# Will this change to a Trainium2 kernel pass its check?

The kernel runs 4 model parts in a row (moonenc, mixerb, ret350, qwenmoe) on the 8 cores of one Trainium2 chip. It is written with Tile and Bass and kept as a source tree under src/, which a build step joins into one file. The check builds it, runs it in the instruction-level simulator with the race detector on, and compares the outputs with a reference. The source before the change passes.

## The change

~~~diff
--- a/src/common/fold.py
+++ b/src/common/fold.py
@@ -5,8 +5,9 @@
         g = gain[:, c : c + 1]
         if c < again:
             other = chunks + c
-            nc.scalar.activation(work, raw[:, other, :], ACT.Copy, scale=gain[:, other : other + 1])
-            nc.vector.scalar_tensor_tensor(w[:, c, :], raw[:, c, :], g, work, op0=ALU.mult, op1=ALU.add)
+            part = work[c % len(work)]
+            nc.scalar.activation(part, raw[:, other, :], ACT.Copy, scale=gain[:, other : other + 1])
+            nc.vector.scalar_tensor_tensor(w[:, c, :], raw[:, c, :], g, part, op0=ALU.mult, op1=ALU.add)
         else:
             nc.vector.tensor_scalar(w[:, c, :], raw[:, c, :], g, None, op0=ALU.mult)
         yield
--- a/src/common/rank0.py
+++ b/src/common/rank0.py
@@ -1,6 +1,32 @@
+from concourse.libnrt import ArmIdentity
+from concourse.replica_groups import get_dma_mask_from_physical
+from src.common.base import CORES, ENGINE
 from src.common.tokens import block_rows, every_row
+NODE = 128
+HOME = {ArmIdentity(i, n=NODE).logical: ArmIdentity(i, n=NODE).pa for i in range(NODE)}
+def route(arm):
+    rank = arm.logical % CORES
+    home = HOME[arm.logical - rank]
+    return rank, home, get_dma_mask_from_physical(arm.pa.phys, home.phys)
+def send(k, slots, mine, every):
+    cc, arrived = k.exchange.cc, k.exchange.free.pop(0)
+    masks = [route(ArmIdentity(i, n=NODE))[2] for i in range(NODE) if ArmIdentity(i, n=NODE).logical in range(1, CORES)]
+    total = sum(m.bit_count() for m in masks)
+    for arm in k.tc.SwitchCoreId([ENGINE.Pool], n=NODE):
+        rank, home, mask = route(arm)
+        if rank:
+            cc.remote_dma(slots[rank], mine, remote_sem=arrived, pid=home.pnc, routing_id=home.rid, dma_engine_mask=mask)
+        else:
+            cc.wait_inc(arrived, total, acquire=[every])
+def on_rank0(k, engines, emit):
+    for arm in k.tc.SwitchCoreId(engines, n=NODE):
+        if arm.logical % CORES == 0:
+            emit()
 def store_rows(k, out, every, mine, first_token, blocks):
-    k.exchange.gather(every, mine, "R p f -> S p R f")
-    for m in range(blocks):
-        k.nc.sync.dma_start(out=every_row(out, m, first_token).rearrange("r a n -> a r n"), in_=every[block_rows(m)])
+    def emit():
+        for m in range(blocks):
+            rows = every_row(out, m, first_token)
+            k.nc.sync.dma_start(out=rows[1:], in_=every[1:, block_rows(m)])
+            k.nc.sync.dma_start(out=rows[0], in_=mine[block_rows(m)])
+    on_rank0(k, [ENGINE.SP], emit)
 
--- a/src/common/stream.py
+++ b/src/common/stream.py
@@ -1,7 +1,7 @@
 from dataclasses import dataclass
 from concourse import mybir
 RING = 6
-DESCRIPTOR = 1024
+DESCRIPTOR = 256
 DMA_INC = 16
 @dataclass(frozen=True)
 class Load:
@@ -9,6 +9,10 @@
     index: tuple
     src: object
     cut: bool = False
+def columns(buf, src, first=slice(None)):
+    n = src.shape[2]
+    parts = [(slice(None), first, slice(a, min(a + DESCRIPTOR, n))) for a in range(0, n, DESCRIPTOR)]
+    return [Load(buf, part, src[part]) for part in parts]
 @dataclass(frozen=True)
 class Group:
     stage: str
--- a/src/mixerb/plan.py
+++ b/src/mixerb/plan.py
@@ -1,11 +1,11 @@
 from src.common.arena import Buf
 from src.common.base import BF16, F32
 from src.common.norms import SCRATCH
-from src.common.stream import Group, Load
+from src.common.stream import Group, Load, columns
 from src.common.tokens import BLOCKS, ROWS, every_row
 from src.mixerb.config import C_HID, CC, HC, KC, PER_CORE, T_HID, TC, TOKENS, WIDTH
 STAGES = ["mx.norm", "mx.tok", "mx.chan"]
-SMALL, UP, DOWN = "m0.out", "m0.out", ("m1.attn", "m1.out")
+SMALL, UP, DOWN = "m0.out", ("m1.attn", "m1.out"), ("m1.out", "mx.chan")
 def bufs():
     return [
         Buf("mx.x", (ROWS, WIDTH), F32, "mx.norm", "mx.chan"),
@@ -19,7 +19,7 @@
         Buf("mx.btu", (1, T_HID), BF16, SMALL, "mx.tok"),
         Buf("mx.wtd", (128, TC, TOKENS), BF16, SMALL, "mx.norm"),
         Buf("mx.wtdp", (128, TC, 8, ROWS), BF16, "m1.qkv", "mx.tok"),
-        Buf("mx.btd16", (ROWS, 1), BF16, "setup", "m1.qkv"),
+        Buf("mx.btd16", (ROWS, 1), BF16, "m1.qkv", "m1.qkv"),
         Buf("mx.btd", (ROWS, 1), F32, "m1.qkv", "mx.chan"),
         Buf("mx.thidT", (128, TC, PER_CORE), BF16, "mx.tok", "mx.tok"),
         Buf("mx.tm", (ROWS, 8, PER_CORE), BF16, "mx.tok", "mx.chan"),
@@ -29,7 +29,7 @@
         Buf("mx.hn", (ROWS, WIDTH), BF16, "mx.chan", "mx.chan"),
         Buf("mx.hT", (128, KC, ROWS), BF16, "mx.chan", "mx.chan"),
         Buf("mx.xT", (128, CC, ROWS), F32, "mx.chan", "mx.chan"),
-        Buf("mx.wup", (128, KC, C_HID), BF16, UP, "mx.chan"),
+        Buf("mx.wup", (128, KC, C_HID), BF16, UP[0], "mx.chan"),
         Buf("mx.wdown", (128, HC, WIDTH), BF16, DOWN[0], "mx.chan"),
         Buf("mx.wide", (128, 2, 512 // ROWS, ROWS), F32, "mx.chan", "mx.chan"),
         Buf("mx.hidT", (128, HC, ROWS), BF16, "mx.chan", "mx.chan"),
@@ -39,8 +39,8 @@
     whole = (slice(None),)
     cols = lambda v: v.rearrange("(p c) -> p c", c=KC)
     up, down = g("w_c0up").rearrange("(p c) n -> p c n", c=KC), g("w_c0down").rearrange("(c p) n -> p c n", p=128)
-    half = lambda i: (slice(None), slice(None), slice(C_HID // 2 * i, C_HID // 2 * (i + 1)))
-    some = lambda i: (slice(None), slice(HC // 2 * i, HC // 2 * (i + 1)))
+    half = lambda n, i: slice(n // 2 * i, n // 2 * (i + 1))
+    ups = [Load("mx.wup", (slice(None), half(KC, i)), up[:, half(KC, i)], True) for i in range(2)]
     small = [
         Load("mx.gt", whole, g("g_t0").partition_broadcast(ROWS)),
         Load("mx.bt", whole, g("b_t0").partition_broadcast(ROWS)),
@@ -52,7 +52,7 @@
         Group(SMALL, [Load("mx.wtd", whole, g("w_td0").rearrange("(c p) n -> p c n", p=128))]),
         Group(SMALL, small),
         Group(SMALL, [Load("mx.wtu", (slice(None), m), every_row(g("w_tu0"), m)) for m in range(BLOCKS)]),
-        Group(UP, [Load("mx.wup", half(i), up[half(i)]) for i in range(2)]),
-        *(Group(DOWN[i], [Load("mx.wdown", some(i), down[some(i)])]) for i in range(2)),
+        *(Group(UP[i], [ups[i]]) for i in range(2)),
+        *(Group(DOWN[i], columns("mx.wdown", down, half(HC, i))) for i in range(2)),
     ]
 
--- a/src/mixerb/start.py
+++ b/src/mixerb/start.py
@@ -1,7 +1,7 @@
 from src.common.base import CORES
 from src.common.tokens import PLACES, block_rows, own_rows
-def load_rows(k, pid):
-    for rows, part in own_rows(k.ins["mixerb_b_td0"].unsqueeze(1), pid):
+def load_rows(k):
+    for rows, part in own_rows(k.ins["mixerb_b_td0"].unsqueeze(1), k.nc.scalar.partition_id()):
         k.nc.scalar.dma_start(out=k.buf("mx.btd16")[rows], in_=part)
 def reorder(k):
     nc = k.nc
--- a/src/moonenc/plan.py
+++ b/src/moonenc/plan.py
@@ -17,11 +17,12 @@
     ]
     for i in range(LAYERS):
         p, meet = f"m{i}.", ("setup", "m0.attn")[i]
-        start, late = ("setup", "m0.attn")[i], ("setup", "m0.out")[i]
+        up = ("setup", "m0.out")[i]
+        start, late = ("setup", "m0.attn")[i], ("m0.attn", "m0.out")[i]
         out += [
             Buf(p + "wqkv", (KP, 3, KC, WIDTH), BF16, start, p + "qkv"),
             Buf(p + "wo", (KP, KC, WIDTH), BF16, start, p + "out"),
-            Buf(p + "wup", (KP + 1, KC, HIDDEN), BF16, start, p + "mlp"),
+            Buf(p + "wup", (KP + 1, KC, HIDDEN), BF16, up, p + "mlp"),
             Buf(p + "wdown", (128, HC, WIDTH), BF16, late, p + "mlp"),
             Buf(p + "bdown", (1, WIDTH), BF16, late, p + "mlp"),
             Buf(p + "ga", (KP, KC), BF16, start, p + "qkv"),
@@ -53,13 +54,13 @@
     tables = [Load("m." + n, (slice(None), m), every_row(ins["moonenc_" + n], m)) for n in ("cos", "sin") for m in range(BLOCKS)]
     out = []
     for i in range(LAYERS):
-        p, s, late = f"m{i}.", ("setup", "m0.attn")[i], ("setup", "m0.out")[i]
+        p, s, late = f"m{i}.", ("setup", "m0.attn")[i], ("m0.attn", "m0.out")[i]
         qkv = [Load(p + "wqkv", (slice(None), j), rows(g(n, i)), True) for j, n in ((1, "w_k"), (2, "w_v"), (0, "w_q"))]
         out += [
             Group(s, [Load(p + "ga", whole, gain(g("g_a", i)))] + qkv),
             *([Group(s, tables)] if i == 0 else []),
             Group(s, [Load(p + "wo", whole, rows(g("w_o", i)), True), Load(p + "gm", whole, gain(g("g_m", i)))]),
-            Group(s, [Load(p + "wup", (slice(0, KP),), rows(g("w_up", i)), True), Load(p + "wup", (slice(KP, KP + 1), KC - 1), g("b_up", i).unsqueeze(0))]),
+            Group(("setup", "m0.out")[i], [Load(p + "wup", (slice(0, KP),), rows(g("w_up", i)), True), Load(p + "wup", (slice(KP, KP + 1), KC - 1), g("b_up", i).unsqueeze(0))]),
             Group(late, [Load(p + "wdown", whole, g("w_down", i).rearrange("(c p) n -> p c n", p=128)), Load(p + "bdown", whole, g("b_down", i).unsqueeze(0))]),
         ]
     return out
--- a/src/moonenc/start.py
+++ b/src/moonenc/start.py
@@ -1,9 +1,13 @@
 from src.common.rope import pair_tables
 from src.common.tokens import own_rows
 from src.moonenc.config import HEAD, KP, LAYERS, VPAD
-def load_rows(k, pid):
-    for rows, part in own_rows(k.ins["moonenc_x"], pid):
-        k.nc.scalar.dma_start(out=k.buf("m.x16")[rows], in_=part)
+def load_rows(k):
+    nc = k.nc
+    queues = [(nc.scalar, nc.scalar.partition_id()), (nc.sync, nc.sync.partition_id())]
+    loads = [list(own_rows(k.ins["moonenc_x"], pid)) for _, pid in queues]
+    for m in range(len(loads[0])):
+        rows, part = loads[m % 2][m]
+        queues[m % 2][0].dma_start(out=k.buf("m.x16")[rows], in_=part)
 def pads(k):
     for i in range(LAYERS):
         p = f"m{i}."
--- a/src/qwenmoe/norm.py
+++ b/src/qwenmoe/norm.py
@@ -9,8 +9,8 @@
     rms_columns(k, r[:], sq[:], 0, 6, EPS)
     pairs = lambda v: v.rearrange("p c (h a) -> p c h a", h=2)
     spread = r[:].rearrange("p (h a) -> p h a", h=2).unsqueeze(1).to_broadcast([128, KC, 2, 16])
-    nc.vector.tensor_tensor(mine[:].rearrange("p (a h) c -> p c h a", h=2), pairs(x), spread, op=ALU.mult)
-    k.exchange.gather(k.buf("qw.hT")[:].rearrange("p (r t) c -> p r (t c)", t=ROWS), mine[:].rearrange("p t c -> p (t c)"), "R p f -> S p R f")
+    nc.vector.tensor_tensor(mine[:].rearrange("p c (a h) -> p c h a", h=2), pairs(x), spread, op=ALU.mult)
+    k.exchange.gather(k.buf("qw.hT")[:].rearrange("p r c t -> p r (c t)"), mine[:].rearrange("p c t -> p (c t)"), "R p f -> S p R f")
     k.warm(12, 7)
 def residual(k):
     nc, x2 = k.nc, k.buf("qw.x2")
--- a/src/qwenmoe/out_proj.py
+++ b/src/qwenmoe/out_proj.py
@@ -1,4 +1,5 @@
-from src.common.base import ALU, CORES, F32
+from src.common import rank0
+from src.common.base import ALU, CORES, ENGINE, F32
 from src.common.matmul import accumulate
 from src.common.tokens import BLOCK
 from src.qwenmoe.config import BLOCKS, COLS, OC
@@ -9,8 +10,14 @@
         pairs = [(mix[:, c // 2, c % 2, u::BLOCKS], k.buf("qw.wo")[:, c, :]) for c in range(OC)]
         accumulate(nc, ps[:], pairs)
         nc.vector.tensor_tensor(y[:, u], k.buf("qw.xcols")[:, u], ps[:], op=ALU.add)
-    k.exchange.gather(every[:].rearrange("p r u c -> p r (u c)"), y[:].rearrange("p u c -> p (u c)"), "R p f -> S p R f")
+    rank0.send(k, every[:].rearrange("p r f -> r p f"), y[:].rearrange("p u c -> p (u c)"), every[:])
+    own = every[:, 0, :].rearrange("p (u c) -> p u c", u=BLOCKS)
+    nc.gpsimd.tensor_copy(own, y[:])
+def store(k):
+    every = k.buf("qw.yall")[:].rearrange("p s (u c) -> u p s c", u=BLOCKS)
     out = k.outs[3].rearrange("(r a u) (s c) -> u (r a) s c", r=CORES, a=BLOCK, s=CORES)
-    for u in range(BLOCKS):
-        nc.sync.dma_start(out=out[u], in_=every[:, :, u, :])
+    def emit():
+        for u, queue in enumerate((k.nc.sync, k.nc.scalar)):
+            queue.dma_start(out=out[u], in_=every[u])
+    rank0.on_rank0(k, [ENGINE.SP, ENGINE.Activation], emit)
 
--- a/src/qwenmoe/plan.py
+++ b/src/qwenmoe/plan.py
@@ -5,7 +5,7 @@
 STAGES = ["qw.norm", "qw.qkv", "qw.attn", "qw.out"]
 SHARD = ("core_a", "core_b", "hbm")
 SHARDS = {f"qwenmoe_w_{n}": (None, SHARD) for n in "qkvo"} | {f"qwenmoe_b_{n}": (SHARD,) for n in "qkv"}
-LOAD, FOLD, OUT = "mx.chan", "rt.mlp", "rt.mlp"
+LOAD, FOLD, OUT = "rt.qkvg", "rt.mlp", "rt.out"
 def bufs():
     return [
         Buf("qw.raw", (128, 2 * KC, 3 * COLS), BF16, LOAD, FOLD),
@@ -13,13 +13,14 @@
         Buf("qw.w", (128, KC, 3 * COLS), BF16, FOLD, "qw.qkv"),
         Buf("qw.b", (1, 3 * COLS), BF16, LOAD, "qw.qkv"),
         Buf("qw.wo", (128, OC, COLS), BF16, OUT, "qw.out"),
-        Buf("qw.tables", (128, 2, 2, 64), BF16, LOAD, "rt.norm"),
-        Buf("qw.turns", (128, 2, TOKENS), BF16, "rt.norm", "qw.qkv"),
+        Buf("qw.tables", (128, 2, 2, 64), BF16, LOAD, "rt.out"),
+        Buf("qw.turns", (128, 2, TOKENS), BF16, "rt.out", "qw.qkv"),
         Buf("qw.mask", (128, 128), BF16, "rt.norm", "qw.attn"),
         Buf("qw.sq", (128, KC, ROWS), BF16, "qw.norm", "qw.norm"),
         Buf("qw.r", (128, ROWS), F32, "qw.norm", "qw.norm"),
-        Buf("qw.hTm", (128, ROWS, KC), BF16, "qw.norm", "qw.qkv"),
-        Buf("qw.hT", (128, CORES * ROWS, KC), BF16, "rt.core", "qw.qkv"),
+        Buf("qw.hTm", (128, KC, ROWS), BF16, "qw.norm", "qw.qkv"),
+        Buf("qw.hT", (128, CORES, KC, ROWS), BF16, "rt.core", "qw.qkv"),
+        Buf("qw.hV", (128, KC, TOKENS), BF16, "qw.qkv", "qw.qkv"),
         Buf("qw.x2", (ROWS, WIDTH), BF16, "qw.qkv", "qw.attn"),
         Buf("qw.xcols", (128, BLOCKS, COLS), BF16, "rt.core", "qw.out"),
         Buf("qw.work", (128, 4, TOKENS), F32, "qw.qkv", "qw.qkv"),
@@ -33,7 +34,7 @@
         Buf("qw.mixT", (128, HEADS, TOKENS), BF16, "qw.attn", "qw.out"),
         Buf("qw.mixall", (128, CORES, HEADS, TOKENS), BF16, "rt.core", "qw.out"),
         Buf("qw.y", (128, BLOCKS, COLS), BF16, "qw.out", "qw.out"),
-        Buf("qw.yall", (128, CORES, BLOCKS, COLS), BF16, "rt.core", "end"),
+        Buf("qw.yall", (128, CORES, BLOCKS * COLS), BF16, "rt.core", "end"),
     ]
 def groups(ins):
     g = lambda name: ins["qwenmoe_" + name]
--- a/src/qwenmoe/qkv.py
+++ b/src/qwenmoe/qkv.py
@@ -1,4 +1,4 @@
-from src.common.base import F32
+from src.common.base import CORES, F32
 from src.common.matmul import accumulate
 from src.common.rope import turn
 from src.qwenmoe.config import COLS, HEAD, HEADS, KC, TOKENS
@@ -10,14 +10,16 @@
         for s in range(2):
             for h in range(HEADS):
                 cols = slice(COLS * j + HEAD * h + 64 * s, COLS * j + HEAD * h + 64 * (s + 1))
-                done = accumulate(nc, ps[64 * h : 64 * (h + 1), s, :], [(b[:, cols], ones[0:1, 0:TOKENS])] + [(w[:, c, cols], hT[:, :, c]) for c in range(KC)])
+                done = accumulate(nc, ps[64 * h : 64 * (h + 1), s, :], [(b[:, cols], ones[0:1, 0:TOKENS])] + [(w[:, c, cols], hT[:, :, c, :]) for c in range(KC)])
                 if (j, s, h) == (1, 0, 0):
                     k.stream.gate(done[1])
         out, work = k.buf(f"qw.{n}T"), k.buf("qw.work")
         turn(nc, (out[:, 0], out[:, 1]), (ps[:, 0], ps[:, 1]), cos, sin, [work[:, i] for i in range(4)])
+    hV = k.buf("qw.hV")
+    nc.scalar.copy(hV[:].rearrange("p c (r t) -> p r c t", r=CORES), hT[:])
     ps, cols = k.bank(2, (128, 2, COLS), F32), slice(2 * COLS, 3 * COLS)
     for i in range(2):
-        pairs = [(hT[:, 128 * i : 128 * (i + 1), c], w[:, c, cols]) for c in range(KC)]
+        pairs = [(hV[:, c, 128 * i : 128 * (i + 1)], w[:, c, cols]) for c in range(KC)]
         accumulate(nc, ps[:, i, :], [(ones[0:1, 0:128], b[:, cols])] + pairs)
     nc.scalar.copy(k.buf("qw.v")[:], ps[:])
 
--- a/src/ret350/mlp.py
+++ b/src/ret350/mlp.py
@@ -3,7 +3,7 @@
 from src.common.kernel import GELU, LOG_EXP
 from src.common.norms import rms_columns
 from src.ret350.config import EPS, KC, ROWS
-def emit(k):
+def up(k):
     nc = k.nc
     xT, sq, xg, r, hT, hidT, w = (k.buf("rt." + n) for n in ("xT", "sq2", "xg", "r", "hT2", "hidT", "wup"))
     shape = [128, KC, ROWS]
@@ -16,7 +16,8 @@
     nc.vector.tensor_tensor(hT[:], xg[:], r[:].unsqueeze(1).to_broadcast(shape), op=ALU.mult)
     mlp.up(k, hidT[:], lambda m: [(w[:, c, 128 * m : 128 * (m + 1)], hT[:, c, :]) for c in range(KC)])
     k.table(LOG_EXP)
-    ps = k.bank(4, shape, F32)
-    mlp.down(k, ps, hidT[:], k.buf("rt.wdown"))
-    nc.vector.tensor_tensor(k.buf("y2T")[:], xT[:], ps[:], op=ALU.add)
+def down(k):
+    ps = k.bank(4, [128, KC, ROWS], F32)
+    mlp.down(k, ps, k.buf("rt.hidT")[:], k.buf("rt.wdown"))
+    k.nc.vector.tensor_tensor(k.buf("y2T")[:], k.buf("rt.xT")[:], ps[:], op=ALU.add)
 
--- a/src/ret350/plan.py
+++ b/src/ret350/plan.py
@@ -1,7 +1,7 @@
 from src.common.arena import Buf
 from src.common.base import BF16, CORES, F32, I32
 from src.common.norms import SCRATCH
-from src.common.stream import Group, Load
+from src.common.stream import Group, Load, columns
 from src.ret350.config import BLOCKS, DK, HALF, HC, HEADS, HIDDEN, KC, OC, QKVG, ROWS, TOKENS, WIDTH, YC
 STAGES = ["rt.norm", "rt.qkvg", "rt.core", "rt.out", "rt.mlp"]
 HEAD_SHARD, HALF_SHARD = ("core_a", "core_b"), ("core_a", "core_b", "hbm")
@@ -12,7 +12,7 @@
     "ret350_w_g": (None, HALF_SHARD),
     "ret350_log_decay": (HEAD_SHARD,),
 }
-SMALL, QKV, OUT, UP, DOWN = "m0.out", "m1.out", "mx.chan", "rt.qkvg", "rt.out"
+SMALL, QKV, OUT, UP, DOWN = "m0.out", "mx.chan", "mx.chan", "rt.qkvg", "rt.qkvg"
 def bufs():
     return [
         Buf("rt.tables", (128, 2, 4, 128), BF16, SMALL, "m1.qkv"),
@@ -21,9 +21,9 @@
         Buf("rt.decay", (128, 1), F32, "m1.qkv", "m1.qkv"),
         Buf("rt.gap", (128, TOKENS), I32, "m1.qkv", "m1.qkv"),
         Buf("rt.fade", (128, 2, TOKENS), F32, "m1.qkv", "rt.core"),
-        Buf("rt.raw", (128, KC, QKVG), BF16, QKV, "mx.chan"),
-        Buf("rt.fold", (128, QKVG), F32, "mx.chan", "mx.chan"),
-        Buf("rt.w", (128, YC, QKVG), BF16, "mx.chan", "rt.qkvg"),
+        Buf("rt.raw", (128, KC, QKVG), BF16, QKV, "rt.norm"),
+        Buf("rt.fold", (128, QKVG), F32, "rt.norm", "rt.norm"),
+        Buf("rt.w", (128, YC, QKVG), BF16, "rt.norm", "rt.qkvg"),
         Buf("rt.sq", (128, YC, ROWS), BF16, "rt.norm", "rt.norm"),
         Buf("rt.r", (128, ROWS), F32, "rt.norm", "rt.mlp"),
         Buf("rt.hTm", (128, 16, YC, BLOCKS), BF16, "rt.norm", "rt.qkvg"),
@@ -57,12 +57,11 @@
     cols = lambda a, n: (slice(None), slice(None), slice(a, a + n))
     tables = [Load("rt.tables", (slice(None), i), rows(g(n))) for i, n in enumerate(("cos", "sin"))]
     shards = [("w_q", 0, DK), ("w_k", DK, DK), ("w_v", 2 * DK, HALF), ("w_g", 2 * DK + HALF, HALF)]
-    half = lambda i: cols(HIDDEN // 2 * i, HIDDEN // 2)
     return [
         Group(SMALL, [Load("rt.decay16", whole, g("log_decay").partition_broadcast(128))] + tables),
         *(Group(QKV, [Load("rt.raw", cols(a, n), rows(g(name)))]) for name, a, n in shards),
-        Group(OUT, [Load("rt.wo", whole, rows(g("w_o")))]),
-        Group(UP, [Load("rt.wup", half(i), rows(g("w_up"))[half(i)]) for i in range(2)]),
-        Group(DOWN, [Load("rt.wdown", whole, rows(g("w_down")))]),
+        Group(OUT, columns("rt.wo", rows(g("w_o")))),
+        Group(UP, columns("rt.wup", rows(g("w_up")))),
+        Group(DOWN, columns("rt.wdown", rows(g("w_down")))),
     ]
 
--- a/src/schedule.py
+++ b/src/schedule.py
@@ -13,38 +13,39 @@
 ORDERED = {ENGINE.PE, ENGINE.Activation, ENGINE.DVE, ENGINE.Pool, ENGINE.SP}
 def all_bufs():
     hand = [
-        Buf("y0", (80, 416), BF16, "mx.norm", "mx.tok"),
+        Buf("y0", (80, 416), BF16, "mx.norm", "mx.chan"),
         Buf("y1T", (128, 6, 80), BF16, "mx.chan", "rt.out"),
-        Buf("y1", (80, 768), BF16, "rt.qkvg", "rt.core"),
+        Buf("y1", (80, 768), BF16, "rt.qkvg", "rt.out"),
         Buf("y2T", (128, 8, 64), BF16, "rt.mlp", "qw.qkv"),
-        Buf("y2", (64, 1024), BF16, "qw.qkv", "qw.attn"),
+        Buf("y2", (64, 1024), BF16, "qw.qkv", "qw.out"),
     ]
     shared = consts.bufs("setup", "end") + vectors.bufs("m0.out", "qw.qkv") + hand
     return shared + moon_plan.bufs() + mixer_plan.bufs() + ret_plan.bufs() + qwen_plan.bufs()
 def steps(k, ins, outs):
     nc = k.nc
-    every = [nc.dram_tensor(f"y{i}all", [rows, CORES, n], BF16)[:, :, :] for i, (rows, n) in enumerate(((80, 416), (80, 768), (64, 1024)))]
+    every = [nc.dram_tensor(f"y{i}all", [CORES, rows, n], BF16)[:, :, :] for i, (rows, n) in enumerate(((80, 416), (80, 768), (64, 1024)))]
     meet = lambda *names, also=(): k.exchange.meet([*(k.buf(n)[:] for n in names), *also], len(names) + len(also))
+    send = lambda i: rank0.send(k, every[i], k.buf(f"y{i}")[:], every[i])
     store = lambda i, first, blocks: rank0.store_rows(k, outs[i], every[i], k.buf(f"y{i}")[:], first, blocks)
     def setup():
         k.table(LOG_EXP)
-        pid = nc.scalar.partition_id()
-        moon_start.load_rows(k, pid)
-        mixer_start.load_rows(k, pid)
+        moon_start.load_rows(k)
         consts.make(k)
         meet("m0.all", "m0.mix")
         moon_start.pads(k)
     def late_setup():
+        mixer_start.load_rows(k)
         consts.make_late(k)
         vectors.make(k, 5)
         ret_start.tables(k)
         ret_start.fade(k)
         mixer_start.reorder(k)
     def ret_fold():
-        for _ in fold(k, k.buf("rt.w"), k.buf("rt.raw"), vectors.columns(k, "ret350_g_a"), 6, 2, k.buf("rt.fold")[:]):
+        for _ in fold(k, k.buf("rt.w"), k.buf("rt.raw"), vectors.columns(k, "ret350_g_a"), 6, 2, [k.buf("rt.fold")[:]]):
             pass
     def qwen_fold():
-        for c, _ in enumerate(fold(k, k.buf("qw.w"), k.buf("qw.raw"), vectors.columns(k, "qwenmoe_g_a"), 8, 8, k.buf("qw.fold")[:, 0])):
+        work = [k.buf("qw.fold")[:, i] for i in range(2)]
+        for _ in fold(k, k.buf("qw.w"), k.buf("qw.raw"), vectors.columns(k, "qwenmoe_g_a"), 8, 8, work):
             pass
     out = {"setup": [setup]}
     for i in range(2):
@@ -55,17 +56,17 @@
     out["m1.qkv"] += [late_setup]
     out["m1.attn"] += [lambda: meet("mx.hch", "mx.tmall", also=[every[0]])]
     out["mx.norm"] = [lambda: norm.emit(k)]
-    out["mx.tok"] = [lambda: token_mix.emit(k), lambda: store(0, 0, 5), lambda: meet("rt.hT", "rt.sgall", "rt.mixall", also=[every[1]])]
-    out["mx.chan"] = [lambda: channel_norm.emit(k), ret_fold, lambda: channel_mlp.emit(k)]
-    out["rt.norm"] = [lambda: ret_norm.emit(k), lambda: qwen_start.tables(k), lambda: qwen_start.mask(k)]
+    out["mx.tok"] = [lambda: token_mix.emit(k), lambda: send(0), lambda: meet("rt.hT", "rt.sgall", "rt.mixall", also=[every[1]])]
+    out["mx.chan"] = [lambda: channel_norm.emit(k), lambda: channel_mlp.emit(k), lambda: store(0, 0, 5)]
+    out["rt.norm"] = [lambda: ret_norm.emit(k), ret_fold]
     out["rt.qkvg"] = [lambda: qkvg.emit(k), lambda: hand_over.tokens_first(k, k.buf("y1")[:], k.buf("y1T")[:], 6, nc.scalar.copy)]
-    out["rt.core"] = [lambda: retention.emit(k), lambda: store(1, 0, 5), lambda: meet("qw.hT", "qw.xcols", "qw.mixall", "qw.yall", also=[every[2]])]
-    out["rt.out"] = [lambda: gate.emit(k), lambda: ret_out.emit(k)]
-    out["rt.mlp"] = [lambda: ret_mlp.emit(k), qwen_fold]
+    out["rt.core"] = [lambda: retention.emit(k), lambda: send(1), lambda: meet("qw.hT", "qw.xcols", "qw.mixall", "qw.yall", also=[every[2]])]
+    out["rt.out"] = [lambda: gate.emit(k), lambda: ret_out.emit(k), lambda: store(1, 0, 5), lambda: qwen_start.tables(k), lambda: qwen_start.mask(k)]
+    out["rt.mlp"] = [lambda: ret_mlp.up(k), qwen_fold, lambda: ret_mlp.down(k)]
     out["qw.norm"] = [lambda: qwen_norm.emit(k)]
     out["qw.qkv"] = [lambda: hand_over.tokens_first(k, k.buf("y2")[:], k.buf("y2T")[:], 3, nc.scalar.copy), lambda: qwen_qkv.emit(k), lambda: qwen_norm.residual(k)]
-    out["qw.attn"] = [lambda: qwen_attention.emit(k), lambda: store(2, 128, 4)]
-    out["qw.out"] = [lambda: qwen_out.emit(k)]
+    out["qw.attn"] = [lambda: qwen_attention.emit(k), lambda: send(2)]
+    out["qw.out"] = [lambda: qwen_out.emit(k), lambda: store(2, 128, 4), lambda: qwen_out.store(k)]
     return out
 def run(tc, stack, ins, outs):
     arena = Arena(tc, stack, all_bufs(), STAGES)
~~~

## Review

Nothing has been printed yet except the change itself, which rewrites gathers into rank0.send, moves buffers and reorders loads. Where does src/schedule.py place each meet and store, and how are engines ordered?

~~~text
$ cat -n src/schedule.py | sed -n '1,80p'
1	from src.common import consts, hand_over, rank0, vectors
2	from src.common.arena import Arena, Buf
3	from src.common.base import BF16, CORES, ENGINE
4	from src.common.fold import fold
5	from src.common.kernel import LOG_EXP, Kernel
6	from src.common.stream import Group, Stream
7	from src.mixerb import channel_mlp, channel_norm, norm, plan as mixer_plan, start as mixer_start, token_mix
8	from src.moonenc import attention, mlp, out_proj, plan as moon_plan, qkv, start as moon_start
9	from src.qwenmoe import attention as qwen_attention, norm as qwen_norm, out_proj as qwen_out, plan as qwen_plan, qkv as qwen_qkv, start as qwen_start
10	from src.ret350 import gate, mlp as ret_mlp, norm as ret_norm, out_proj as ret_out, plan as ret_plan, qkvg, retention, start as ret_start
11	STAGES = ["setup", *moon_plan.STAGES, *mixer_plan.STAGES, *ret_plan.STAGES, *qwen_plan.STAGES, "end"]
12	SHARDS = ret_plan.SHARDS | qwen_plan.SHARDS
13	ORDERED = {ENGINE.PE, ENGINE.Activation, ENGINE.DVE, ENGINE.Pool, ENGINE.SP}
14	def all_bufs():
15	    hand = [
16	        Buf("y0", (80, 416), BF16, "mx.norm", "mx.tok"),
17	        Buf("y1T", (128, 6, 80), BF16, "mx.chan", "rt.out"),
18	        Buf("y1", (80, 768), BF16, "rt.qkvg", "rt.core"),
19	        Buf("y2T", (128, 8, 64), BF16, "rt.mlp", "qw.qkv"),
20	        Buf("y2", (64, 1024), BF16, "qw.qkv", "qw.attn"),
21	    ]
22	    shared = consts.bufs("setup", "end") + vectors.bufs("m0.out", "qw.qkv") + hand
23	    return shared + moon_plan.bufs() + mixer_plan.bufs() + ret_plan.bufs() + qwen_plan.bufs()
24	def steps(k, ins, outs):
25	    nc = k.nc
26	    every = [nc.dram_tensor(f"y{i}all", [rows, CORES, n], BF16)[:, :, :] for i, (rows, n) in enumerate(((80, 416), (80, 768), (64, 1024)))]
27	    meet = lambda *names, also=(): k.exchange.meet([*(k.buf(n)[:] for n in names), *also], len(names) + len(also))
28	    store = lambda i, first, blocks: rank0.store_rows(k, outs[i], every[i], k.buf(f"y{i}")[:], first, blocks)
29	    def setup():
30	        k.table(LOG_EXP)
31	        pid = nc.scalar.partition_id()
32	        moon_start.load_rows(k, pid)
33	        mixer_start.load_rows(k, pid)
34	        consts.make(k)
35	        meet("m0.all", "m0.mix")
36	        moon_start.pads(k)
37	    def late_setup():
38	        consts.make_late(k)
39	        vectors.make(k, 5)
40	        ret_start.tables(k)
41	        ret_start.fade(k)
42	        mixer_start.reorder(k)
43	    def ret_fold():
44	        for _ in fold(k, k.buf("rt.w"), k.buf("rt.raw"), vectors.columns(k, "ret350_g_a"), 6, 2, k.buf("rt.fold")[:]):
45	            pass
46	    def qwen_fold():
47	        for c, _ in enumerate(fold(k, k.buf("qw.w"), k.buf("qw.raw"), vectors.columns(k, "qwenmoe_g_a"), 8, 8, k.buf("qw.fold")[:, 0])):
48	            pass
49	    out = {"setup": [setup]}
50	    for i in range(2):
51	        for s, f in (("qkv", qkv.emit), ("attn", attention.emit), ("out", out_proj.emit), ("mlp", mlp.emit)):
52	            out[f"m{i}.{s}"] = [lambda f=f, i=i: f(k, i)]
53	    out["m0.qkv"] += [lambda: moon_start.tables(k)]
54	    out["m0.attn"] += [lambda: meet("m1.all", "m1.mix")]
55	    out["m1.qkv"] += [late_setup]
56	    out["m1.attn"] += [lambda: meet("mx.hch", "mx.tmall", also=[every[0]])]
57	    out["mx.norm"] = [lambda: norm.emit(k)]
58	    out["mx.tok"] = [lambda: token_mix.emit(k), lambda: store(0, 0, 5), lambda: meet("rt.hT", "rt.sgall", "rt.mixall", also=[every[1]])]
59	    out["mx.chan"] = [lambda: channel_norm.emit(k), ret_fold, lambda: channel_mlp.emit(k)]
60	    out["rt.norm"] = [lambda: ret_norm.emit(k), lambda: qwen_start.tables(k), lambda: qwen_start.mask(k)]
61	    out["rt.qkvg"] = [lambda: qkvg.emit(k), lambda: hand_over.tokens_first(k, k.buf("y1")[:], k.buf("y1T")[:], 6, nc.scalar.copy)]
62	    out["rt.core"] = [lambda: retention.emit(k), lambda: store(1, 0, 5), lambda: meet("qw.hT", "qw.xcols", "qw.mixall", "qw.yall", also=[every[2]])]
63	    out["rt.out"] = [lambda: gate.emit(k), lambda: ret_out.emit(k)]
64	    out["rt.mlp"] = [lambda: ret_mlp.emit(k), qwen_fold]
65	    out["qw.norm"] = [lambda: qwen_norm.emit(k)]
66	    out["qw.qkv"] = [lambda: hand_over.tokens_first(k, k.buf("y2")[:], k.buf("y2T")[:], 3, nc.scalar.copy), lambda: qwen_qkv.emit(k), lambda: qwen_norm.residual(k)]
67	    out["qw.attn"] = [lambda: qwen_attention.emit(k), lambda: store(2, 128, 4)]
68	    out["qw.out"] = [lambda: qwen_out.emit(k)]
69	    return out
70	def run(tc, stack, ins, outs):
71	    arena = Arena(tc, stack, all_bufs(), STAGES)
72	    groups = moon_plan.groups(ins) + [Group("m0.out", vectors.loads(ins))] + mixer_plan.groups(ins) + ret_plan.groups(ins) + qwen_plan.groups(ins)
73	    k = Kernel(tc, ins, outs, arena, Stream(tc, arena, groups))
74	    todo = steps(k, ins, outs)
75	    stack.enter_context(tc.manual_schedule(engines=ORDERED))
76	    for stage in STAGES:
77	        arena.enter(stage)
78	        with tc.nc.named_scope(stage):
79	            for step in todo.get(stage, ()):
80	                step()
~~~

How does src/common/arena.py place buffers, and what does it demand of the changed stage ranges in the plans?

~~~text
$ cat -n src/common/arena.py | sed -n '1,56p'
1	from dataclasses import dataclass
2	from src.common.base import PSUM, nbytes
3	SBUF_BYTES = 205 * 1024
4	BANK_BYTES = 2048
5	BANKS = 8
6	ALIGN = 64
7	@dataclass(frozen=True)
8	class Buf:
9	    name: str
10	    shape: tuple
11	    dtype: object
12	    first: str
13	    last: str
14	    @property
15	    def size(self):
16	        n = nbytes(self.dtype)
17	        for d in self.shape[1:]:
18	            n *= d
19	        return -(-n // ALIGN) * ALIGN
20	def solve(bufs, stages):
21	    at = {s: i for i, s in enumerate(stages)}
22	    placed, offsets = [], {}
23	    for b in sorted(bufs, key=lambda b: (-b.size, at[b.first])):
24	        assert b.name not in offsets and at[b.first] <= at[b.last], b
25	        taken = sorted((o, o + p.size) for o, p in placed if at[p.first] <= at[b.last] and at[b.first] <= at[p.last])
26	        offset = 0
27	        for low, high in taken:
28	            if offset + b.size <= low:
29	                break
30	            offset = max(offset, high)
31	        placed.append((offset, b))
32	        offsets[b.name] = offset
33	    return offsets, max(o + p.size for o, p in placed)
34	class Arena:
35	    def __init__(self, tc, stack, bufs, stages):
36	        self.bufs = {b.name: b for b in bufs}
37	        self.stages = stages
38	        self.offsets, self.used = solve(bufs, stages)
39	        assert self.used <= SBUF_BYTES, f"the plan needs {self.used} of {SBUF_BYTES} bytes"
40	        self.sbuf = stack.enter_context(tc.tile_pool(name="arena", bufs=1))
41	        self.psum = stack.enter_context(tc.tile_pool(name="banks", bufs=1, space=PSUM))
42	        self.stage = stages[0]
43	        self.live, self.count = {}, 0
44	    def enter(self, stage):
45	        self.stage = stage
46	    def get(self, name):
47	        b, at = self.bufs[name], self.stages.index
48	        assert at(b.first) <= at(self.stage) <= at(b.last), f"{name} used in {self.stage}, planned {b.first}..{b.last}"
49	        if name not in self.live:
50	            tag = name.replace(".", "_")
51	            self.live[name] = self.sbuf.tile(list(b.shape), b.dtype, name=tag, tag=tag, offset=self.offsets[name])
52	        return self.live[name]
53	    def bank(self, first, shape, dtype):
54	        self.count += 1
55	        tag = f"bank{first}_{self.count}"
56	        return self.psum.tile(list(shape), dtype, name=tag, tag=tag, offset=first * BANK_BYTES)
~~~

The lines so far do not show how loads are queued or gated. What do the lines of src/common/stream.py hold for RING, DESCRIPTOR, Group order and gates, which the change alters through the smaller descriptor and the new columns helper?

~~~text
$ grep -rnE '.*' src/common/stream.py
1:from dataclasses import dataclass
2:from concourse import mybir
3:RING = 6
4:DESCRIPTOR = 1024
5:DMA_INC = 16
6:@dataclass(frozen=True)
7:class Load:
8:    buf: str
9:    index: tuple
10:    src: object
11:    cut: bool = False
12:@dataclass(frozen=True)
13:class Group:
14:    stage: str
15:    loads: list
16:class Stream:
17:    def __init__(self, tc, arena, groups):
18:        self.tc, self.nc, self.arena = tc, tc.nc, arena
19:        self.groups = list(groups)
20:        self.ring = [tc.alloc_semaphore(f"stream{i}") for i in range(RING)]
21:        self.turn, self.held_by = 0, None
22:    def gate(self, ins):
23:        self.held_by = ins
24:    def pump(self, stage):
25:        for g in self.groups:
26:            if g.stage == stage:
27:                self.start(g.loads)
28:    def start(self, loads):
29:        sem = self.ring[self.turn % RING]
30:        self.turn += 1
31:        names = list(dict.fromkeys(x.buf for x in loads))
32:        with self.tc.tile_critical(name="load_" + names[0].replace(".", "_"), done={(sem, DMA_INC * len(loads)): [self.arena.get(n)[:] for n in names]}) as section:
33:            for x in loads:
34:                cut = dict(max_dma_last_dim=DESCRIPTOR) if x.cut else {}
35:                self.nc.sync.dma_start(out=self.arena.get(x.buf)[x.index], in_=x.src, **cut).then_inc(sem, DMA_INC)
36:        if self.held_by is not None:
37:            info = mybir.DependencyInfo(mybir.DependencyClass.Sync, mybir.DependencyReason.DATA)
38:            self.tc.add_manual_dep(section, self.held_by.ins.name, info, reason="weights wait for the exchange")
39:            self.held_by = None
~~~

The arena and stream lines showed overlap free placement by stage interval, and six ring semaphores with a done count per section. What do the last lines of src/schedule.py say of pump, leave and the order against the steps?

~~~text
$ cat -n src/schedule.py | sed -n '76,82p'
76	    for stage in STAGES:
77	        arena.enter(stage)
78	        with tc.nc.named_scope(stage):
79	            for step in todo.get(stage, ()):
80	                step()
81	            k.stream.pump(stage)
82	    k.exchange.leave()
~~~

Line 81 of src/schedule.py pumps after the stage's steps. The change loads mx.wdown's second half at stage mx.chan. Which steps in src/mixerb read wdown and wup, and in what stage?

~~~text
$ grep -rnE '.*' src/mixerb/channel_mlp.py
1:from src.common import mlp, vectors
2:from src.common.base import ALU, F32
3:from src.common.kernel import LOG_EXP
4:from src.common.tokens import ROWS
5:from src.mixerb.config import CC, HC, KC
6:def emit(k):
7:    nc = k.nc
8:    hT, up, down, hidT = k.buf("mx.hT"), k.buf("mx.wup"), k.buf("mx.wdown"), k.buf("mx.hidT")
9:    pairs = lambda m: [(up[:, c, 128 * m : 128 * (m + 1)], hT[:, c, :]) for c in range(KC)]
10:    mlp.up(k, hidT[:], pairs, vectors.columns(k, "mixerb_b_c0up"), k.buf("mx.wide"))
11:    k.table(LOG_EXP)
12:    ps = k.bank(4, (128, CC, ROWS), F32)
13:    mlp.down(k, ps, hidT[:], down)
14:    nc.vector.tensor_tensor(k.buf("y1T")[:], ps[:], k.buf("mx.xT")[:], op=ALU.add)
~~~

Which lines in the whole of src/ name pump, the stream's start, or any wdown buffer, so that a load of mx.wdown other than by plan can be ruled in or out?

~~~text
$ grep -rnE 'pump|stream\.|wdown|mlp\.down' src
src/qwenmoe/qkv.py:15:                    k.stream.gate(done[1])
src/mixerb/channel_mlp.py:8:    hT, up, down, hidT = k.buf("mx.hT"), k.buf("mx.wup"), k.buf("mx.wdown"), k.buf("mx.hidT")
src/mixerb/channel_mlp.py:13:    mlp.down(k, ps, hidT[:], down)
src/mixerb/plan.py:33:        Buf("mx.wdown", (128, HC, WIDTH), BF16, DOWN[0], "mx.chan"),
src/mixerb/plan.py:56:        *(Group(DOWN[i], [Load("mx.wdown", some(i), down[some(i)])]) for i in range(2)),
src/mixerb/channel_norm.py:12:    k.stream.gate(first)
src/schedule.py:81:            k.stream.pump(stage)
src/ret350/mlp.py:20:    mlp.down(k, ps, hidT[:], k.buf("rt.wdown"))
src/ret350/gate.py:11:            k.stream.gate(first)
src/ret350/plan.py:51:        Buf("rt.wdown", (128, HC, WIDTH), BF16, DOWN, "rt.mlp"),
src/ret350/plan.py:66:        Group(DOWN, [Load("rt.wdown", whole, rows(g("w_down")))]),
src/ret350/out_proj.py:7:    mlp.down(k, ps, k.buf("rt.yT")[:], k.buf("rt.wo"))
src/ret350/qkvg.py:14:                k.stream.gate(done[0])
src/common/stream.py:24:    def pump(self, stage):
src/moonenc/mlp.py:13:    hT, up, down, hidT, x = k.buf(p + "hT"), k.buf(p + "wup"), k.buf(p + "wdown"), k.buf(p + "hidT"), k.buf("m.x")
src/moonenc/plan.py:25:            Buf(p + "wdown", (128, HC, WIDTH), BF16, late, p + "mlp"),
src/moonenc/plan.py:63:            Group(late, [Load(p + "wdown", whole, g("w_down", i).rearrange("(c p) n -> p c n", p=128)), Load(p + "bdown", whole, g("b_down", i).unsqueeze(0))]),
src/moonenc/attention.py:16:        k.stream.gate(first)
src/moonenc/out_proj.py:9:    k.stream.gate(strided(nc, ps, k.buf(p + "mix")[:].rearrange("t h e -> t (h e)"), k.buf("ident"), KC))
~~~

The mixer lines show wdown read in channel_mlp line 13 in mx.chan, while line 81 of src/schedule.py pumps mx.chan afterwards, and the list shows pump called there alone. What do the libraries say about a read of unwritten or stale SBUF, at build or in the simulator?

~~~text
$ grep -rnE '[Uu]ninit|unwritten|never written|before (it is |being )?written|stale (read|data)|not written|read-before-write|read before write' lib/concourse
(library or docs, not printed)
~~~

The mixer lines leave open whether mlp.down reads every chunk of the down weights. What do the lines of src/common/mlp.py read, chunk by chunk, in up and down?

~~~text
$ grep -rnE '.*' src/common/mlp.py
1:from src.common.base import ACT, ALU, F32
2:from src.common.matmul import accumulate
3:BANKS = (0, 1, 2, 3)
4:def up(k, hidT, pairs, bias=None, wide=None):
5:    nc, (_, chunks, rows) = k.nc, hidT.shape
6:    per_bank = 512 // rows
7:    for g, a in enumerate(range(0, chunks, per_bank)):
8:        part = slice(a, min(a + per_bank, chunks))
9:        n = part.stop - a
10:        ps = k.bank(BANKS[g % len(BANKS)], (128, n, rows), F32)
11:        for m in range(a, part.stop):
12:            accumulate(nc, ps[:, m - a, :], pairs(m))
13:        src = ps[:]
14:        if bias is not None:
15:            src = wide[:, g % 2, 0:n, :]
16:            nc.vector.tensor_tensor(src, ps[:], bias[:, part].unsqueeze(2).to_broadcast([128, n, rows]), op=ALU.add)
17:        nc.scalar.activation(hidT[:, part, :], src, ACT.Gelu_apprx_tanh)
18:def down(k, ps, hidT, w):
19:    for c in range(ps.shape[1]):
20:        accumulate(k.nc, ps[:, c, :], [(w[:, m, 128 * c : 128 * (c + 1)], hidT[:, m, :]) for m in range(hidT.shape[1])])
~~~

mlp.down reads every hidden chunk. The pages on Tile have not been opened. What do docs/ say of reads of unwritten or released tile bytes, of tile_critical with done counts, and of the checks by the simulator?

~~~text
$ grep -rnE '[Uu]ninit|unwritten|never written|stale|tile_critical|NaN|released|SwitchCoreId|bad read' docs
(library or docs, not printed)
~~~

The page grep pointed to docs/trainium-docs/programming-models/02-tile.md lines 118 to 140 for critical sections. What does a section with a done mapping wait for, and how may its semaphore be reused by a later section of the ring?

~~~text
$ cat -n docs/trainium-docs/programming-models/02-tile.md | sed -n '116,190p'
(library or docs, not printed)
~~~

By page line 153, an instruction in the body of a done section is held behind what came before it on its own tensors. By line 157, an increment of a listed semaphore is held until the count of the section before is complete (line 174 excepts increments from other cores). The mixer's sizes decide which part of mx.wdown the second load covers. What do the lines of src/mixerb/config.py give for HC, WIDTH and C_HID?

~~~text
$ grep -rnE '.*' src/mixerb/config.py
1:TOKENS, WIDTH, Y = 640, 768, 416
2:PER_CORE = WIDTH // 8
3:T_HID, TC = 384, 3
4:C_HID, HC = 3072, 24
5:KC = 6
6:CC = 6
7:EPS = 1e-6
8:STAT_PIECES = [slice(0, 384), slice(384, 768)]
~~~

HC is 24 and WIDTH 768, so the late section covers chunks 12 to 23 in three loads. The grep for unwritten reads pointed to lib/concourse/bass_interp_rust.pyi lines 453 to 465 for the uninitialised read check. Does the simulator raise on bytes of an earlier tile as well as on unwritten bytes?

~~~text
$ cat -n lib/concourse/bass_interp_rust.pyi | sed -n '445,470p'
(library or docs, not printed)
~~~

The shadow-memory stub says that with check_uninitialized_reads on, as it is by default, a read of unwritten or foreign bytes raises. Will the run stop at mlp.down reading chunks 12 to 23 of mx.wdown before their load?

## Verdict

1. The change sets the mixer's DOWN to ("m1.out", "mx.chan"). HC is 24 (src/mixerb/config.py line 4), so the second group, half(HC, 1), fills chunks 12 to 23 of mx.wdown.
2. Before: both groups were pumped at m1.attn and m1.out, ahead of mx.chan, and Tile's data wait covered the read.
3. Now: src/schedule.py lines 79 to 81 run a stage's steps first and pump afterwards. channel_mlp runs in mx.chan; line 13 gives mx.wdown to mlp.down, whose lines 18 to 20 read every m below hidT.shape[1], which is 24. The load is later in program order, so Tile makes it wait for the matmuls instead of the reverse. The grep over src/ shows pump called at line 81 alone, so nothing loads those chunks earlier. By the simulator's stub, reading unwritten bytes or those of another tensor raises while check_uninitialized_reads is on, its default.
4. Ring semaphores: closed by the Tile page, lines 147 and 157; listed values count from the section's entry, and the core's own increments are held until the count of the section before is complete.
5. Stage asserts (src/common/arena.py line 48): y0, y1 and y2 fit the stages of their steps. store(0) is traced after the fatal read.
6. Open: the SBUF total after placement (arena.py line 39), acceptance of remote_dma inside arms, send's wait total against real increments, and the split under DESCRIPTOR 256. Each is weighed as less likely than step 3.

Forecast: bad read.

## The check

~~~text
tile_stack_moonenc_mixerb_ret350_qwenmoe.py: 49 modules, 1254 lines
E   concourse.bass_interp.WorkerFailure: Worker process crashed during simulation: 1 (exit code 1), 2 (exit code 1), 3 (exit code 1), 4 (exit code 1), 5 (exit code 1), 6 (exit code 1), 7 (exit code 1), 8 (exit code 1)
E   Worker 1 raised RuntimeError: Attempt to read data for sbuf tensor mx_wdown_853 (id: 86) accessed memory that's potentially conflicting with
E     - m1_qmT_690 (debug: Some(OpDebugInfo(OpDebugInfoData { op_name: None, tensorizer_id: None, filename: Some("tile_stack_moonenc_mixerb_ret350_qwenmoe.py"), lineno: Some(65), bass_funcname: Some("common_arena__Arena.get"), kernel_name: Some("test_tile_stack_moonenc_mixerb_ret350_qwenmoe:timed_kernel/m1.attn"), 
E    [len(self.mem_ids) = 158]
E   caused by RuntimeError: in instruction I-4585: OpDebugInfo(OpDebugInfoData { op_name: None, tensorizer_id: None, filename: Some("tile_stack_moonenc_mixerb_ret350_qwenmoe.py"), lineno: Some(297), bass_funcname: Some("common_matmul__accumulate"), kernel_name: Some("test_tile_stack_moonenc_mixerb_ret350_qwenmoe:timed_kernel/mx.chan"), 
E   (The other workers' errors are in this exception's `raised`, and on stderr.)
1 failed
~~~

## Finding the cause

The check answered yes: accumulate in mx.chan read mx_wdown bytes last written through m1_qmT of m1.attn. What stages do the changed DOWN, its groups and the mixer STAGES name, and where does the source use mx.wdown, so that a stage ahead of the read can be chosen?

~~~text
$ grep -rnE 'DOWN|UP\b|STAGES =|PARTS =|stream\.(gate|pump)|mx\.wdown' src
src/qwenmoe/plan.py:5:STAGES = ["qw.norm", "qw.qkv", "qw.attn", "qw.out"]
src/qwenmoe/qkv.py:15:                    k.stream.gate(done[1])
src/mixerb/channel_mlp.py:8:    hT, up, down, hidT = k.buf("mx.hT"), k.buf("mx.wup"), k.buf("mx.wdown"), k.buf("mx.hidT")
src/mixerb/plan.py:7:STAGES = ["mx.norm", "mx.tok", "mx.chan"]
src/mixerb/plan.py:8:SMALL, UP, DOWN = "m0.out", ("m1.attn", "m1.out"), ("m1.out", "mx.chan")
src/mixerb/plan.py:32:        Buf("mx.wup", (128, KC, C_HID), BF16, UP[0], "mx.chan"),
src/mixerb/plan.py:33:        Buf("mx.wdown", (128, HC, WIDTH), BF16, DOWN[0], "mx.chan"),
src/mixerb/plan.py:55:        *(Group(UP[i], [ups[i]]) for i in range(2)),
src/mixerb/plan.py:56:        *(Group(DOWN[i], columns("mx.wdown", down, half(HC, i))) for i in range(2)),
src/mixerb/channel_norm.py:12:    k.stream.gate(first)
src/schedule.py:11:STAGES = ["setup", *moon_plan.STAGES, *mixer_plan.STAGES, *ret_plan.STAGES, *qwen_plan.STAGES, "end"]
src/schedule.py:82:            k.stream.pump(stage)
src/ret350/config.py:2:WIDTH, Y, DUP = 1024, 768, 256
src/ret350/gate.py:11:            k.stream.gate(first)
src/ret350/plan.py:6:STAGES = ["rt.norm", "rt.qkvg", "rt.core", "rt.out", "rt.mlp"]
src/ret350/plan.py:15:SMALL, QKV, OUT, UP, DOWN = "m0.out", "mx.chan", "mx.chan", "rt.qkvg", "rt.qkvg"
src/ret350/plan.py:49:        Buf("rt.wup", (128, KC, HIDDEN), BF16, UP, "rt.mlp"),
src/ret350/plan.py:51:        Buf("rt.wdown", (128, HC, WIDTH), BF16, DOWN, "rt.mlp"),
src/ret350/plan.py:64:        Group(UP, columns("rt.wup", rows(g("w_up")))),
src/ret350/plan.py:65:        Group(DOWN, columns("rt.wdown", rows(g("w_down")))),
src/ret350/qkvg.py:14:                k.stream.gate(done[0])
src/moonenc/plan.py:7:PARTS = ("qkv", "attn", "out", "mlp")
src/moonenc/plan.py:8:STAGES = [f"m{i}.{s}" for i in range(LAYERS) for s in PARTS]
src/moonenc/attention.py:16:        k.stream.gate(first)
src/moonenc/out_proj.py:9:    k.stream.gate(strided(nc, ps, k.buf(p + "mix")[:].rearrange("t h e -> t (h e)"), k.buf("ident"), KC))
~~~

The printed output cut the worker's message after the stage of m1_qmT. What does check.log add on the byte ranges or further conflicting tensors, and does another read fail beside that of mx_wdown?

~~~text
$ grep -rnE 'Attempt to read|potentially conflicting|^E +- |in instruction|RaceCondition|SemaphoreRace|uninitialized' check.log
17:RuntimeError: in instruction I-4585: OpDebugInfo(OpDebugInfoData { op_name: None, tensorizer_id: None, filename: Some("tile_stack_moonenc_mixerb_ret350_qwenmoe.py"), lineno: Some(297), bass_funcname: Some("common_matmul__accumulate"), kernel_name: Some("test_tile_stack_moonenc_mixe
33:RuntimeError: Attempt to read data for sbuf tensor mx_wdown_853 (id: 86) accessed memory that's potentially conflicting with
37:RuntimeError: in instruction I-4585: OpDebugInfo(OpDebugInfoData { op_name: None, tensorizer_id: None, filename: Some("tile_stack_moonenc_mixerb_ret350_qwenmoe.py"), lineno: Some(297), bass_funcname: Some("common_matmul__accumulate"), kernel_name: Some("test_tile_stack_moonenc_mixe
53:RuntimeError: Attempt to read data for sbuf tensor mx_wdown_853 (id: 86) accessed memory that's potentially conflicting with
57:RuntimeError: in instruction I-4585: OpDebugInfo(OpDebugInfoData { op_name: None, tensorizer_id: None, filename: Some("tile_stack_moonenc_mixerb_ret350_qwenmoe.py"), lineno: Some(297), bass_funcname: Some("common_matmul__accumulate"), kernel_name: Some("test_tile_stack_moonenc_mixe
73:RuntimeError: Attempt to read data for sbuf tensor mx_wdown_853 (id: 86) accessed memory that's potentially conflicting with
77:RuntimeError: in instruction I-4585: OpDebugInfo(OpDebugInfoData { op_name: None, tensorizer_id: None, filename: Some("tile_stack_moonenc_mixerb_ret350_qwenmoe.py"), lineno: Some(297), bass_funcname: Some("common_matmul__accumulate"), kernel_name: Some("test_tile_stack_moonenc_mixe
93:RuntimeError: Attempt to read data for sbuf tensor mx_wdown_853 (id: 86) accessed memory that's potentially conflicting with
97:RuntimeError: in instruction I-4585: OpDebugInfo(OpDebugInfoData { op_name: None, tensorizer_id: None, filename: Some("tile_stack_moonenc_mixerb_ret350_qwenmoe.py"), lineno: Some(297), bass_funcname: Some("common_matmul__accumulate"), kernel_name: Some("test_tile_stack_moonenc_mixe
113:RuntimeError: Attempt to read data for sbuf tensor mx_wdown_853 (id: 86) accessed memory that's potentially conflicting with
117:RuntimeError: in instruction I-4585: OpDebugInfo(OpDebugInfoData { op_name: None, tensorizer_id: None, filename: Some("tile_stack_moonenc_mixerb_ret350_qwenmoe.py"), lineno: Some(297), bass_funcname: Some("common_matmul__accumulate"), kernel_name: Some("test_tile_stack_moonenc_mix
133:RuntimeError: Attempt to read data for sbuf tensor mx_wdown_853 (id: 86) accessed memory that's potentially conflicting with
[cut]
~~~

The log lines printed before the cut name mx_wdown alone as the tensor read, at I-4585 in accumulate, and no race or semaphore error; the source lines confirm that the changed DOWN in src/mixerb/plan.py line 8 puts the second half at mx.chan. Does loading it at mx.norm, two stages before its read, let the whole kernel pass?

The message names a read of mx_wdown in accumulate, within mx.chan, of bytes last written through m1_qmT, a tile of m1.attn. src/mixerb/plan.py line 8 sets DOWN to ("m1.out", "mx.chan"), and line 56 loads the second half of the chunks, 12 to 23 of HC = 24, in the second of these stages. src/schedule.py pumps a stage's groups at line 82, after all the steps of that stage, so channel_mlp's mlp.down in mx.chan reads the 24 chunks before that load is traced. Tile then holds the load back behind the matmuls, and the matmuls find the remains of m1_qmT. The change moved the second entry of DOWN from m1.out to mx.chan. With mx.norm as the stage, the load precedes the read in program order.

~~~diff
--- a/src/mixerb/plan.py
+++ b/src/mixerb/plan.py
@@ -5,7 +5,7 @@
 from src.common.tokens import BLOCKS, ROWS, every_row
 from src.mixerb.config import C_HID, CC, HC, KC, PER_CORE, T_HID, TC, TOKENS, WIDTH
 STAGES = ["mx.norm", "mx.tok", "mx.chan"]
-SMALL, UP, DOWN = "m0.out", ("m1.attn", "m1.out"), ("m1.out", "mx.chan")
+SMALL, UP, DOWN = "m0.out", ("m1.attn", "m1.out"), ("m1.out", "mx.norm")
 def bufs():
     return [
         Buf("mx.x", (ROWS, WIDTH), F32, "mx.norm", "mx.chan"),
~~~

The read of mx_wdown in mx.chan will likely find its own bytes, since the load is traced at mx.norm and the matmuls then wait for its done count. The kernel will likely pass; a later fault in the stores from rank 0 is possible but less likely.

~~~text
tile_stack_moonenc_mixerb_ret350_qwenmoe.py: 49 modules, 1254 lines
Relative error of output 0 in the simulator: 4.239e-03
Relative error of output 1 in the simulator: 5.111e-03
Relative error of output 2 in the simulator: 7.573e-03
Relative error of output 3 in the simulator: 8.316e-03
1 passed
~~~

## Why

In src/mixerb/plan.py the change set the second entry of DOWN to mx.chan, the stage in which channel_mlp hands mx.wdown to mlp.down. The loop in src/schedule.py runs a stage's steps and then calls k.stream.pump(stage), so the load of chunks 12 to 23 was traced behind the matmuls that read all 24 chunks. The failed run stopped in accumulate in mx.chan, on a read of mx_wdown reported as potentially conflicting with m1_qmT, a tile of m1.attn. Replacing mx.chan by mx.norm in that one entry, with the rest of the change kept, gave a pass. In these runs, the kernel failed with half of mx.wdown pumped at the end of the stage whose step reads it, and passed with both halves pumped at the end of earlier stages.

Read before the verdict: src/schedule.py:1-80, src/common/arena.py:1-56, src/schedule.py:76-82, docs/trainium-docs/programming-models/02-tile.md:116-190, lib/concourse/bass_interp_rust.pyi:445-470.
